# Will this change to a Trainium2 kernel pass its check?

The kernel runs 3 model parts in a row (pythia, gemma, granited) on the 8 cores of one Trainium2 chip. It is written with Tile and Bass and kept as a source tree under src/, which a build step joins into one file. The check builds it, runs it in the instruction-level simulator with the race detector on, and compares the outputs with a reference. The source before the change passes.

## The change

~~~diff
--- a/src/gemma/down.py
+++ b/src/gemma/down.py
@@ -10,7 +10,12 @@
 ORDER = [(r, g, j) for some in (range(6), (6, 7)) for g in range(NG) for r in some for j in range(3)]
 def product(k, t):
     z = k.bank("down", [P, COLS])
-    accumulate(k.nc, z[:], [(k.hid[t, g][:, r, j, :], k.w_down[9 * r + 3 * g + j]) for r, g, j in ORDER])
+    pairs = [(k.hid[t, g][:, r, j, :], k.w_down[9 * r + 3 * g + j]) for r, g, j in ORDER]
+    first = len(ORDER) // 3 if t == 2 else len(ORDER)
+    accumulate(k.nc, z[:], pairs[:first], last=first == len(ORDER))
+    if t == 2:
+        finish(k, 0)
+        accumulate(k.nc, z[:], pairs[first:], first=False)
     my_share(k, t, "z", z[:])
     k.last_part = times(k.nc, k.zg[t % 2][:], z[:], k.g_m2[:])
 def finish(k, t):
@@ -32,10 +37,10 @@
     for t in range(NT):
         product(k, t)
         share(k, t, "z")
-        if t:
+        if t == 0:
+            k.ex_hid.settle()
+        if t > 1:
             finish(k, t - 1)
-        else:
-            k.ex_hid.settle()
         yield
 def finish_last(k):
     finish(k, NT - 1)
--- a/src/gemma/heads.py
+++ b/src/gemma/heads.py
@@ -17,13 +17,13 @@
     for g, engine in enumerate(("dve", "act", "dve")):
         transpose_x(k, 0, (g,), engine)
     input_stats(k, 0)
-def first_pair(k):
+def first_keys(k):
     for g, engine in enumerate(("dve", "act", "dve")):
         transpose_x(k, 1, (g,), engine)
+    run(project_k(k, 0))
+def first_values(k):
     input_stats(k, 1)
     input_scale(k, 0)
-def k_and_v(k):
-    run(project_k(k, 0))
     k.rot0, k.rot1 = rotary_tables(k, 0), rotary_tables(k, 1)
     run(k.rot0, 1)
     run(project_v(k, 0))
--- a/src/schedule.py
+++ b/src/schedule.py
@@ -4,7 +4,7 @@
 from src.gemma import plan as gemma_plan
 from src.gemma.down import down, finish_last, next_rows, store_tile
 from src.gemma.gate_up import later_groups
-from src.gemma.heads import attention, first_pair, first_tile, k_and_v, open_kv, second_pair
+from src.gemma.heads import attention, first_keys, first_tile, first_values, open_kv, second_pair
 from src.gemma.middle import first_group, output_projections
 from src.granited import loads as granited_loads
 from src.granited import plan as granited_plan
@@ -39,10 +39,10 @@
     k.loads.advance()
     open_kv(k)
     first_tile(k)
+    first_keys(k)
     run(parts)
-    first_pair(k)
     k.loads.advance()
-    k_and_v(k)
+    first_values(k)
     p.sums.settle()
     second_pair(k)
     return k
@@ -62,11 +62,10 @@
     run(tiles, 1)
     run(steps, 1)
     k.loads.advance(g.last_part)
-    store_tile(g, 0)
     run(tiles, 1)
     run(steps)
     k.loads.advance(g.last_part)
-    store_tile(g, 1)
+    store_tile(g, 0)
     run(tiles)
     k.loads.advance(g.last_part)
     take_input(k, next_rows(g))
~~~

## Review

The diff moves the first projection of keys ahead of the rest of pythia_down in src/schedule.py, moves finish(0) later, into product(2) in src/gemma/down.py, and edits the store_tile calls. From the third file of the diff: in which order do the changed calls run, and what follows store_tile in the tail of the schedule?

~~~text
$ cat -n src/schedule.py | sed -n '1,80p'
1	from src.common.order import run
2	from src.common.relay import Relay
3	from src.gemma import loads as gemma_loads
4	from src.gemma import plan as gemma_plan
5	from src.gemma.down import down, finish_last, next_rows, store_tile
6	from src.gemma.gate_up import later_groups
7	from src.gemma.heads import attention, first_pair, first_tile, k_and_v, open_kv, second_pair
8	from src.gemma.middle import first_group, output_projections
9	from src.granited import loads as granited_loads
10	from src.granited import plan as granited_plan
11	from src.granited.config import LAYERS
12	from src.granited.consts import load_small
13	from src.granited.layers import behind_attention, first_attention, layer, prepare, take_input
14	from src.pythia import loads as pythia_loads
15	from src.pythia import plan as pythia_plan
16	from src.pythia.down import down as pythia_down
17	from src.pythia.head import head
18	from src.pythia.second import second
19	from src.pythia.up import up_beside_attention, up_rest
20	def pythia_stages(program, ins, out):
21	    k = pythia_plan.begin(program, ins, out)
22	    k.loads = pythia_loads.batches(k)
23	    k.loads.advance()
24	    head(k)
25	    second(k)
26	    k.loads.advance()
27	    up_beside_attention(k)
28	    up_rest(k)
29	    return k
30	def pythia_to_gemma(program, p, ins, out):
31	    parts = pythia_down(p)
32	    run(parts, 1)
33	    k = gemma_plan.begin(program, ins, out)
34	    k.loads = gemma_loads.batches(k)
35	    k.loads.advance()
36	    run(parts, 1)
37	    k.x = p.y
38	    gemma_plan.allocate_attention(k)
39	    k.loads.advance()
40	    open_kv(k)
41	    first_tile(k)
42	    run(parts)
43	    first_pair(k)
44	    k.loads.advance()
45	    k_and_v(k)
46	    p.sums.settle()
47	    second_pair(k)
48	    return k
49	def gemma_stages(k):
50	    last = attention(k)
51	    output_projections(k, last)
52	    first_group(k)
53	def gemma_to_granited(program, g, ins, out):
54	    k = granited_plan.begin(program, ins, out)
55	    k.loads, k.keys_relay = granited_loads.batches(k), Relay(k, "keys", ("pe", "dve", "act"))
56	    load_small(k)
57	    later_groups(g)
58	    tiles, steps = down(g), prepare(k)
59	    run(tiles, 1)
60	    k.loads.advance(g.last_part)
61	    run(steps, 1)
62	    run(tiles, 1)
63	    run(steps, 1)
64	    k.loads.advance(g.last_part)
65	    store_tile(g, 0)
66	    run(tiles, 1)
67	    run(steps)
68	    k.loads.advance(g.last_part)
69	    store_tile(g, 1)
70	    run(tiles)
71	    k.loads.advance(g.last_part)
72	    take_input(k, next_rows(g))
73	    k.behind_send[0, "mix"] = [lambda: finish_last(g)]
74	    k.behind_send[0, "x"], k.behind_send[1, "mix"] = [lambda: store_tile(g, 2)], [lambda: store_tile(g, 3)]
75	    behind_attention(k, 0, first_attention(k))
76	    g.ex_out.settle()
77	    return k
78	def schedule(program, ins, outs):
79	    p = pythia_stages(program, ins["pythia"], outs[0])
80	    g = pythia_to_gemma(program, p, ins["gemma"], outs[1])
~~~

Line 65 and line 69 hold store_tile for 0 and 1, lines 73-74 hold finish_last and the stores of 2 and 3; the diff leaves no call for tile 1 in this function. From the hunks on product and finish: what do finish and store_tile write and does anything else in src/gemma/down.py store tile 1?

~~~text
$ cat -n src/gemma/down.py | sed -n '1,75p'
1	from src.common.base import F32, P
2	from src.common.exchange import open_block, row_halves
3	from src.common.handover import store
4	from src.common.matmul import accumulate
5	from src.common.vector import add_scaled, times
6	from src.gemma.config import COLS, D, NG, NT
7	from src.gemma.consts import row_gain
8	from src.gemma.oproj import my_share, scale, share
9	from src.gemma.plan import allocate_down
10	ORDER = [(r, g, j) for some in (range(6), (6, 7)) for g in range(NG) for r in some for j in range(3)]
11	def product(k, t):
12	    z = k.bank("down", [P, COLS])
13	    accumulate(k.nc, z[:], [(k.hid[t, g][:, r, j, :], k.w_down[9 * r + 3 * g + j]) for r, g, j in ORDER])
14	    my_share(k, t, "z", z[:])
15	    k.last_part = times(k.nc, k.zg[t % 2][:], z[:], k.g_m2[:])
16	def finish(k, t):
17	    add_scaled(k.nc, k.out_mine[t][:], k.zg[t % 2][:], scale(k, t, "z"), k.x1[:, t, :])
18	    rows = k.out_rows[t]
19	    if t:
20	        k.ex_out.root(rows, k.out_mine[t][:], lambda rank: rows[:, rank, :])
21	    else:
22	        k.ex_out.all_gather(row_halves(lambda rank, part: rows[part, rank, :], k.out_mine[t]), rows, 32)
23	def store_tile(k, t):
24	    store(k, k.nc.sync, slice(P * t, P * t + P), slice(0, D), k.out_rows[t][:].rearrange("p r c -> p (r c)"))
25	def next_rows(k):
26	    return k.out_rows[0][0:32].rearrange("p r c -> p (r c)")[:, 0:2048]
27	def down(k):
28	    allocate_down(k)
29	    k.map.free("xs")
30	    k.g_m2 = row_gain(k, k.map.tile("xs", "g_m2", [P, COLS], F32), 1)
31	    k.ex_out = open_block(k, "gemma_out", [k.rows["z"], *k.out_rows], 2 * NT, 6)
32	    for t in range(NT):
33	        product(k, t)
34	        share(k, t, "z")
35	        if t:
36	            finish(k, t - 1)
37	        else:
38	            k.ex_hid.settle()
39	        yield
40	def finish_last(k):
41	    finish(k, NT - 1)
~~~

Lines 23-24 of down.py show store_tile writing one row block from out_rows[t], and no call to it inside down.py. The main hazard is a lost store of block 1; others are zg reuse, split accumulation and ex_out or semaphore order. Where in src/ are store_tile, accumulate, out_rows and behind_send named?

~~~text
$ grep -rnE 'store_tile|def accumulate|out_rows|behind_send|first_pair|k_and_v|last_part|ex_out' src
src/schedule.py:5:from src.gemma.down import down, finish_last, next_rows, store_tile
src/schedule.py:7:from src.gemma.heads import attention, first_pair, first_tile, k_and_v, open_kv, second_pair
src/schedule.py:43:    first_pair(k)
src/schedule.py:45:    k_and_v(k)
src/schedule.py:60:    k.loads.advance(g.last_part)
src/schedule.py:64:    k.loads.advance(g.last_part)
src/schedule.py:65:    store_tile(g, 0)
src/schedule.py:68:    k.loads.advance(g.last_part)
src/schedule.py:69:    store_tile(g, 1)
src/schedule.py:71:    k.loads.advance(g.last_part)
src/schedule.py:73:    k.behind_send[0, "mix"] = [lambda: finish_last(g)]
src/schedule.py:74:    k.behind_send[0, "x"], k.behind_send[1, "mix"] = [lambda: store_tile(g, 2)], [lambda: store_tile(g, 3)]
src/schedule.py:76:    g.ex_out.settle()
src/gemma/down.py:15:    k.last_part = times(k.nc, k.zg[t % 2][:], z[:], k.g_m2[:])
src/gemma/down.py:18:    rows = k.out_rows[t]
src/gemma/down.py:20:        k.ex_out.root(rows, k.out_mine[t][:], lambda rank: rows[:, rank, :])
src/gemma/down.py:22:        k.ex_out.all_gather(row_halves(lambda rank, part: rows[part, rank, :], k.out_mine[t]), rows, 32)
src/gemma/down.py:23:def store_tile(k, t):
src/gemma/down.py:24:    store(k, k.nc.sync, slice(P * t, P * t + P), slice(0, D), k.out_rows[t][:].rearrange("p r c -> p (r c)"))
src/gemma/down.py:26:    return k.out_rows[0][0:32].rearrange("p r c -> p (r c)")[:, 0:2048]
src/gemma/down.py:31:    k.ex_out = open_block(k, "gemma_out", [k.rows["z"], *k.out_rows], 2 * NT, 6)
src/gemma/plan.py:82:    k.out_rows = m.tiles("out", "out_rows", NT, [P, N_CORES, COLS])
src/gemma/loads.py:7:    k_and_v = [in_steps(k.wk, rows("w_k"), 6), in_steps(k.wv, rows("w_v"), 6)]
src/gemma/loads.py:8:    return [whole(k.ga_raw, k.ins["g_a"].rearrange("(p k) -> p k", p=P)), *k_and_v, in_steps(k.wq, rows("w_q"), 6)]
src/gemma/heads.py:20:def first_pair(k):
src/gemma/heads.py:25:def k_and_v(k):
src/gemma/oproj.py:16:    block = k.ex_out if n == "z" else k.ex_mix
src/common/matmul.py:2:def accumulate(nc, out, pairs, first=True, last=True, **how):
src/granited/plan.py:15:    m, c, k.streamed, k.behind_send = k.map, {}, {}, {}
src/granited/attention.py:10:    for step in k.behind_send.get((l, what), ()):
src/granited/residual.py:33:    k.out_rows = k.map.tile("rows", "out_rows", [BATCH, D])
src/granited/residual.py:34:    k.ex_rows = open_block(k, "granited_rows", [k.out_rows], 1, 1)
src/granited/residual.py:44:    k.ex_rows.root(k.out_rows, fin, lambda rank: k.out_rows[:, OWN * rank : OWN * rank + OWN])
src/granited/residual.py:45:    store(k, nc.sync, slice(0, BATCH), slice(0, D), k.out_rows[:])
~~~

The grep over src/ lists the store_tile calls at lines 65, 69 and 74 of src/schedule.py, so the changed source likely never stores block 1. Another hazard is project_k moved ahead of the advance at line 44 of src/schedule.py. From src/gemma/loads.py, named by the grep: which advance brings w_k?

~~~text
$ cat -n src/gemma/loads.py | sed -n '1,60p'
1	from functools import partial
2	from src.common.base import N_CORES, P
3	from src.common.stream import Batches, Load, in_steps, whole
4	from src.gemma.config import COLS
5	def projections(k):
6	    rows = lambda name: k.ins[name].rearrange("(p k) c -> p k c", p=P)
7	    k_and_v = [in_steps(k.wk, rows("w_k"), 6), in_steps(k.wv, rows("w_v"), 6)]
8	    return [whole(k.ga_raw, k.ins["g_a"].rearrange("(p k) -> p k", p=P)), *k_and_v, in_steps(k.wq, rows("w_q"), 6)]
9	def tables(k):
10	    parts = [(k.rot_raw[:, i, :, :], k.ins[n].rearrange("(t p) e -> p t e", p=P)) for i, n in enumerate(("cos", "sin"))]
11	    return [Load([k.rot_raw], parts)]
12	def small_gains(k):
13	    rows = [(k.g2_raw[:, i, :], k.ins[n].rearrange("(o c) -> o c", o=1)) for i, n in enumerate(("g_a2", "g_m2"))]
14	    main, rest = k.ins["g_m"][0:256], k.ins["g_m"][256:288]
15	    return [
16	        Load([k.g2_raw], rows),
17	        whole(k.gm_raw, main.rearrange("(p j) -> p j", j=2)),
18	        whole(k.gr_raw, rest.rearrange("(i j) -> i j", j=2)),
19	    ]
20	def output_weights(k):
21	    return [in_steps(k.wo, k.ins["w_o"].rearrange("(k p) c -> p k c", p=P), 2)]
22	def rest(k, name):
23	    w, pieces = k.w_rest[name], []
24	    for r in range(N_CORES):
25	        rows = k.ins[name][COLS * r + 256 : COLS * (r + 1), :].rearrange("(i j) c -> i j c", j=2)
26	        pieces.append((w[16 * r : 16 * r + 16, :, :], rows))
27	    return [Load([w], pieces)]
28	def main_rows(k, name, g, step):
29	    if (name, g) not in k.w_all:
30	        k.w_all[name, g] = k.map.tile(f"w{g}", f"{name}{g}", [P, 16, 384])
31	    w, cols = k.w_all[name, g], slice(384 * g, 384 * (g + 1))
32	    dst = w[:].rearrange("p (R j) c -> p R j c", j=2)
33	    src = k.ins[name].rearrange("(R q) c -> R q c", q=COLS)[:, 0:256, cols].rearrange("R (p j) c -> p R j c", j=2)
34	    pieces = [(r, j) for r in range(0, N_CORES, step) for j in range(2)]
35	    return [Load([w], [(dst[:, r : r + step, j, :], src[:, r : r + step, j, :]) for r, j in pieces])]
36	def down(k, region, count):
37	    k.map.free(region)
38	    rows, loads = k.ins["w_down"].rearrange("(n i p) c -> n p i c", p=P, i=2), []
39	    for _ in range(count):
40	        n = len(k.w_down) // 2
41	        w = k.map.tile(region, f"w_down{n}", [P, 2, COLS])
42	        k.w_down += [w[:, 0, :], w[:, 1, :]]
43	        loads.append(whole(w, rows[n]))
44	    return loads
45	def batches(k):
46	    gate_up = lambda g, step: [partial(main_rows, k, name, g, step) for name in ("w_gate", "w_up")]
47	    first = [partial(projections, k), partial(small_gains, k), partial(output_weights, k)]
48	    first += [partial(rest, k, "w_gate"), partial(rest, k, "w_up")]
49	    units = [partial(tables, k), *gate_up(0, 2), *gate_up(1, 8), *gate_up(2, 8)]
50	    units += [partial(down, k, *place) for place in (("wo", 8), ("w0", 21), ("down1", 7))]
51	    return Batches(k.stream, "gemma", first + units, (5, 1, 2, 2, 3, 1, 1))
~~~

Lines 45-51 of src/gemma/loads.py show projections, with w_k, inside the first batch of five, and tables in the second batch of one, so w_k is issued by line 35 of src/schedule.py. The hazard left is in src/gemma/heads.py, the second file of the diff: where do project_k, input_stats and input_scale run?

~~~text
$ cat -n src/gemma/heads.py | sed -n '1,75p'
1	from src.common.base import ACTF, P
2	from src.common.exchange import open_block
3	from src.common.handover import own_columns
4	from src.common.matmul import accumulate, transposed
5	from src.common.order import run
6	from src.common.softmax import exp_rows, masked_shift, scale_rows
7	from src.gemma.config import CAP, COLS, NT, SCORE
8	from src.gemma.consts import make_mask, one_plus
9	from src.gemma.qkv import (
10	    input_scale, input_stats, project_k, project_q, project_v, rotary_tables, rotate_k, transpose_x,
11	)
12	def open_kv(k):
13	    k.ex_kv = open_block(k, "gemma_kv", [*k.k_raw, *k.v], 4, 4)
14	def first_tile(k):
15	    k.nc.scalar.preload_act_table_set("exp_and_others")
16	    one_plus(k, k.ga, k.ga_raw[:])
17	    for g, engine in enumerate(("dve", "act", "dve")):
18	        transpose_x(k, 0, (g,), engine)
19	    input_stats(k, 0)
20	def first_pair(k):
21	    for g, engine in enumerate(("dve", "act", "dve")):
22	        transpose_x(k, 1, (g,), engine)
23	    input_stats(k, 1)
24	    input_scale(k, 0)
25	def k_and_v(k):
26	    run(project_k(k, 0))
27	    k.rot0, k.rot1 = rotary_tables(k, 0), rotary_tables(k, 1)
28	    run(k.rot0, 1)
29	    run(project_v(k, 0))
30	def second_pair(k):
31	    for t in (2, 3):
32	        transpose_x(k, t, (0, 1), "dve")
33	        transpose_x(k, t, (2,), "act")
34	        if t == 2:
35	            run(k.rot0)
36	    input_stats(k, 2)
37	    input_stats(k, 3)
38	    for t in range(NT):
39	        own_columns(k, k.xs[:, t, :], k.x[t], COLS)
40	    k.consts.build("ones_row", "ones32", "ident32")
41	    rotate_k(k, 0)
42	    run(project_k(k, 1))
43	    input_scale(k, 1)
44	    run(project_v(k, 1))
45	    run(k.rot1, 1)
46	def attend(k, t):
47	    nc, first = k.nc, max(t - 2, 0)
48	    keys = list(range(first, t + 1))
49	    n = P * len(keys)
50	    s = k.bank("scores", [P, n])
51	    for u in sorted({j // 2 for j in keys}):
52	        mine = [j for j in keys if j // 2 == u]
53	        lo, hi = mine[0], mine[-1] + 1
54	        cols = slice(P * (lo % 2), P * (lo % 2) + P * (hi - lo))
55	        pairs = [(k.qT[t][:, h, :], k.kT[u][:, h, cols]) for h in range(2)]
56	        accumulate(nc, s[:, P * (lo - first) : P * (hi - first)], pairs)
57	    b = k.att[t % 2]
58	    th, p, st = b["th"][:, 0:n], b["p"][:, 0:n], b["st"]
59	    nc.scalar.activation(out=th, in_=s[:], func=ACTF.Tanh, scale=SCORE)
60	    mask = k.mask[:, 3 - len(keys) :, :].rearrange("p a b -> p (a b)")
61	    masked_shift(nc, th, st[:, 0:1], th, mask, CAP)
62	    exp_rows(nc, p, th, st[:, 0:1], negated=True, total=st[:, 1:2])
63	    scale_rows(nc, p, p, st[:, 2:3], st[:, 1:2])
64	    yield
65	    ps = transposed(k, "probs", [P, len(keys), P], [p[:, P * i : P * i + P] for i in range(len(keys))])
66	    pT = b["pT"][:, 0:n].rearrange("p (a b) -> p a b", b=P)
67	    nc.vector.tensor_copy(pT, ps[:])
68	    yield
69	    mix = k.bank("mix", [P, 2, P])
70	    for h in range(2):
71	        accumulate(nc, mix[:, h, :], [(k.v[j // 2][:, h, j % 2, :], pT[:, i, :]) for i, j in enumerate(keys)])
72	    nc.scalar.copy(k.mix[t][:], mix[:])
73	    k.ex_mix.everyone(k.mixT[t][:], k.mix[t][:], "R p h q -> S p R h q")
74	def attention(k):
75	    k.nc.vector.memset(k.zeros[:], 0.0)
~~~

Lines 14-29 of src/gemma/heads.py show that first_keys would transpose k.x tile 1 and project before line 42 of src/schedule.py runs the rest of pythia_down, while k.x is p.y by line 37. From pythia_down, imported at line 16: is tile 1 of y written in the first two steps or only in the rest?

~~~text
$ cat -n src/pythia/down.py | sed -n '1,70p'
1	from src.common.base import N_CORES, P
2	from src.common.matmul import accumulate
3	from src.common.relay import Relay, bank_pipeline
4	from src.pythia.attention import owns_rest
5	from src.pythia.config import CW, NF, NT
6	from src.pythia.sums import add_and_share, last_residual, open_sums, residuals, store_rows, sum_last
7	def down_matmuls(k, ps, i, c0, w):
8	    nc = k.nc
9	    ts, cs = slice(i * P, (i + 1) * P), slice(c0, c0 + w)
10	    pairs = [(k.mixT[:, j, ts], k.w_o[j][:, cs]) for j in range(2)]
11	    pairs += [(k.hid[f][:, ts], k.w_down[f][:, cs]) for f in range(NF)]
12	    accumulate(nc, ps, pairs[:-1], last=False)
13	    for arm in nc.tensor.switch_core_id(n=128):
14	        if owns_rest(arm.logical % N_CORES, i):
15	            accumulate(nc, ps, [(k.mixR[:, ts], k.w_o[2][:, cs])], first=False, last=False)
16	    return accumulate(nc, ps, pairs[-1:], first=False)
17	def down_group(k, n, g, part):
18	    chunks = [(a, CW) for a in range(0, g.n * CW, CW)]
19	    if g is k.groups[-1]:
20	        a, w = chunks.pop()
21	        chunks += [(a, w // 2), (a + w // 2, w // 2)]
22	    banks = [k.bank("down", [P, CW]) for _ in range(2)]
23	    steps = [
24	        (
25	            lambda ps, a=a, w=w: down_matmuls(k, ps[:, 0:w], g.i, g.c0 + a, w), "act",
26	            lambda ps, a=a, w=w: k.nc.scalar.copy(part[:, a : a + w], ps[:, 0:w]), [part] * (a == chunks[-1][0]),
27	        )
28	        for a, w in chunks
29	    ]
30	    bank_pipeline(k.down_relay, f"down{n}", steps, banks, [*k.w_down, *k.w_o, k.mixT, k.mixR, *k.hid])
31	def down(k):
32	    k.down_relay = Relay(k, "down", ("pe", "act"))
33	    k.rest_block.settle()
34	    open_sums(k)
35	    residuals(k)
36	    last_residual(k)
37	    yield
38	    parts = []
39	    for n, g in enumerate(k.groups):
40	        region = f"part{min(n, NT - 1) % 2}"
41	        if n in (2, 3):
42	            k.sums.release(parts[n - 2])
43	            k.map.free(region)
44	        parts.append(k.map.tile(region, f"parts{n}", [P, g.n * CW]))
45	        down_group(k, n, g, parts[n])
46	        g.sums.send(parts[n])
47	        if n:
48	            add_and_share(k, k.groups[n - 1])
49	        if n > 1:
50	            store_rows(k, n - 2)
51	    yield
52	    sum_last(k)
53	    store_rows(k, NT - 1)
~~~

The same lines of src/gemma/heads.py name project_k, transpose_x, input_stats and input_scale from src/gemma/qkv.py at lines 9-11. From that file: does project_k read anything that input_stats of tile 1 or input_scale writes, what does it send, and which bank does it take?

~~~text
$ cat -n src/gemma/qkv.py | sed -n '1,75p'
1	from src.common.base import P
2	from src.common.matmul import accumulate, accumulating, transposed
3	from src.common.norms import gain, rstd_pow, square_sum
4	from src.common.vector import rotate, times
5	from src.gemma.config import D, EPS, KD, ROOT_D
6	def input_stats(k, t):
7	    square_sum(k.nc, k.x[t][:, 0:D], k.junk_x[:], ROOT_D, k.sx[:, t : t + 1])
8	def input_scale(k, u):
9	    two = slice(2 * u, 2 * u + 2)
10	    k.nc.gpsimd.tensor_scalar_add(k.sx_eps[:, two], k.sx[:, two], EPS)
11	    rstd_pow(k, k.ra[:, two], k.sx_eps[:, two])
12	def rotary_tables(k, u):
13	    nc = k.nc
14	    for i in range(2):
15	        for t in (2 * u, 2 * u + 1):
16	            gain(nc, "dve", k.rot[:, i, t, :], k.rot_raw[:, i, t, :], k.ra[:, t : t + 1])
17	    yield
18	    ps = transposed(k, "rot", [P, 4, P], [k.rot[:, i, 2 * u + t, :] for i in range(2) for t in range(2)])
19	    cos, sin = (ps[:, 2 * i : 2 * i + 2, :].rearrange("p t q -> p (t q)") for i in range(2))
20	    cols = slice(256 * u, 256 * u + 256)
21	    nc.vector.tensor_copy(k.cs[:, 0, cols], cos)
22	    nc.vector.tensor_copy(k.cs[:, 2, cols], sin)
23	    nc.vector.tensor_scalar_mul(k.cs[:, 1, cols], sin, -1.0)
24	def transpose_x(k, t, groups, engine):
25	    src = k.x[t][:, 0:D].rearrange("p (m k) -> p k m", k=KD)
26	    xT, cols = k.xT[t // 2], slice(P * (t % 2), P * (t % 2) + P)
27	    for g in groups:
28	        ps = transposed(k, "xT", [P, 6, P], [src[:, 6 * g + j, :] for j in range(6)])
29	        six = slice(6 * g, 6 * g + 6)
30	        if engine == "dve":
31	            times(k.nc, xT[:, six, cols], ps[:], k.ga[:, six].unsqueeze(2).to_broadcast([P, 6, P]))
32	            continue
33	        for j in range(6):
34	            gain(k.nc, engine, xT[:, 6 * g + j, cols], ps[:, j, :], k.ga[:, 6 * g + j : 6 * g + j + 1])
35	def project_k(k, u):
36	    ps = k.bank("k", [P, 256])
37	    yield from accumulating(k.nc, ps[:], [(k.wk[:, c, :], k.xT[u][:, c, :]) for c in range(KD)], (8,))
38	    k.nc.vector.tensor_copy(k.k_mine[u][:], ps[:])
39	    k.ex_kv.pair([k.k_raw[u][:, h, :] for h in range(2)], k.k_mine[u][:], k.k_raw[u])
40	def turn(k, out, raw, cols, scratch):
41	    cos, sins = k.cs[:, 0:1, cols].to_broadcast(list(raw.shape)), [k.cs[:, 1 + h, cols] for h in range(2)]
42	    rotate(k.nc.vector, out, raw, cos, sins, [t[:] for t in scratch], lambda t, h: t[:, h, :])
43	def rotate_k(k, u):
44	    turn(k, k.kT[u][:], k.k_raw[u][:], slice(256 * u, 256 * u + 256), k.tmp_k)
45	def project_v(k, u):
46	    ps = k.bank("v", [P, 2, P])
47	    for i in range(2):
48	        accumulate(k.nc, ps[:, i, :], [(k.xT[u][:, c, P * i : P * i + P], k.wv[:, c, :]) for c in range(KD)])
49	        if i == 0:
50	            yield
51	    for i in range(2):
52	        gain(k.nc, "act", k.v_mine[u][:, i, :], ps[:, i, :], k.ra[:, 2 * u + i : 2 * u + i + 1])
53	    k.ex_kv.pair([k.v[u][:, h, :, :] for h in range(2)], k.v_mine[u][:], k.v[u])
54	def project_q(k, t):
55	    ps, cols = k.bank("q", [P, 2, P]), slice(P * (t % 2), P * (t % 2) + P)
56	    for h in range(2):
57	        pairs = [(k.wq[:, c, P * h : P * h + P], k.xT[t // 2][:, c, cols]) for c in range(KD)]
58	        yield from accumulating(k.nc, ps[:, h, :], pairs, (8, 17)[: 2 - h])
59	    raw = k.q_raw[t % 2]
60	    k.nc.scalar.copy(raw[:], ps[:])
61	    turn(k, k.qT[t][:], raw[:], slice(P * t, P * t + P), k.tmp_q)
~~~

Lines 51-53 of src/pythia/down.py leave sum_last and the last store for the rest, and lines 35-39 of src/gemma/qkv.py read xT and wk, not sx or ra, then call ex_kv.pair. That exchange now precedes sum_last. From open_block at line 2 of src/gemma/down.py: which semaphores do blocks share, and what do pair and settle wait on?

~~~text
$ cat -n src/common/exchange.py | sed -n '1,80p'
1	import concourse.bass as bass
2	from src.common.base import GROUP, N_CORES
3	from src.common.routes import BY_XOR, TO_ROOT, arms, engines, route
4	RING = 59
5	class Exchange:
6	    def __init__(self, tc):
7	        self.tc, self.blocks = tc, []
8	def open_block(k, name, outs, arrivals, lanes):
9	    blocks = k.exchange.blocks
10	    blocks.append(Block(k.exchange.tc, name, outs, arrivals, lanes, first=not blocks))
11	    return blocks[-1]
12	class Block:
13	    def __init__(self, tc, name, outs, arrivals, lanes, first):
14	        self.tc = tc
15	        n = RING if first else arrivals + lanes
16	        self.block = tc.collective(replica_groups=GROUP, shared_outs=[o[:] for o in outs], sems=n, stream=name)
17	        self.cc = self.block.__enter__()
18	        slots = list(self.cc.sems)[n - arrivals - lanes :]
19	        self.arrivals, self.lanes = slots[:arrivals], slots[arrivals:]
20	        self.unread = []
21	        self.expected = {}
22	    def arrival(self):
23	        sem = self.arrivals.pop(0)
24	        self.expected[id(sem)] = 0
25	        return sem
26	    def landed(self, sem, acquire):
27	        return self.cc.wait_inc(sem, self.expected.pop(id(sem)), acquire=[a[:] for a in acquire])
28	    def _lane(self):
29	        lane = self.lanes.pop(0)
30	        self.lanes.append(lane)
31	        while any(u[0] is lane for u in self.unread):
32	            self.settle_oldest()
33	        return lane
34	    def settle_oldest(self):
35	        lane = self.unread[0][0]
36	        mine = [u for u in self.unread if u[0] is lane]
37	        self.unread = [u for u in self.unread if u[0] is not lane]
38	        count = sum(u[1] for u in mine)
39	        sources = [source for u in mine for source in u[2]]
40	        self.cc.wait_inc(lane, count, acquire_for_writing=sources, block_collective=True)
41	    def settle(self, keep=0):
42	        while len(self.unread) > keep:
43	            self.settle_oldest()
44	    def release(self, tile):
45	        while any(source.tensor.name == tile[:].tensor.name for u in self.unread for source in u[2]):
46	            self.settle_oldest()
47	    def _sent(self, lane, count, sources):
48	        if self.block is not None:
49	            self.block.__exit__(None, None, None)
50	            self.block = None
51	        self.unread.append((lane, count, sources))
52	    def broadcast(self, dst, src, to=None, **pattern):
53	        arrived, lane = to or self.arrivals.pop(0), self._lane()
54	        inc = self.cc.remote_dma_broadcast_einops(dst, src, remote_sem=arrived, local_sem=lane, **pattern)
55	        self._sent(lane, self.tc.nc.gpsimd.remote_dma_broadcast_local_sem_inc, [src])
56	        if to is None:
57	            self.cc.wait_inc(arrived, inc, acquire=[dst])
58	        else:
59	            self.expected[id(to)] += inc
60	    def everyone(self, dst, src, pattern):
61	        self.broadcast(dst, src, repeat=pattern)
62	    def direct(self, sends, landing, packets=None):
63	        arrived, lane = self.arrivals.pop(0), self._lane()
64	        due, sent = [], set()
65	        for rank, chip in arms(self.tc):
66	            due = due or arriving(sends, chip)
67	            mine = [(route(chip[rank], chip[to], mask), chip[to], dst, src) for to, mask, dst, src in sends(rank, chip)]
68	            self.cc.remote_dma_fused([transfer(*one, arrived, packets) for one in mine], local_sem=lane)
69	            sent.add(sum(engines(mask) for mask, *_ in mine))
70	            if len(set(due)) > 1 and due[rank]:
71	                self.cc.wait_inc(arrived, due[rank], acquire=[landing[:]])
72	        (count,) = sent
73	        self._sent(lane, count, [src for *_, src in mine])
74	        if len(set(due)) == 1:
75	            self.cc.wait_inc(arrived, due[0], acquire=[landing[:]])
76	    def to_mate(self, dst, src, landing):
77	        self.direct(lambda rank, chip: [(rank ^ 1, None, dst(rank), src(rank))], landing)
78	    def pair(self, slots, src, landing):
79	        two = lambda rank: ((rank ^ 1, 0x00FF), (rank, 0xFF00))
80	        self.direct(lambda rank, chip: [(to, mask, slots[rank & 1], src) for to, mask in two(rank)], landing)
~~~

Lines 22-57 of src/common/exchange.py show arrivals popped in call order, lanes reused with a settle, and the block exited at its first send. The changed loop keeps share 0, share 1, finish 0, share 2 in order. From the import at line 8 of src/gemma/down.py: do scale, my_share and share use the tensor engine, banks or tiles that collide with the opened sum of tile 2?

~~~text
$ cat -n src/gemma/oproj.py | sed -n '1,50p'
1	from src.common.base import P
2	from src.common.matmul import accumulating, transposed
3	from src.common.norms import gain, rstd_pow, square_sum
4	from src.common.vector import add_scaled, times
5	from src.gemma.config import COLS, EPS, ROOT_D
6	MEANS = "yxz"
7	def my_share(k, t, n, values):
8	    i = MEANS.index(n)
9	    square_sum(k.nc, values, k.junk[:, 0 : values.shape[1]], ROOT_D, k.tok[t]["mine"][:, i : i + 1])
10	def share(k, t, n):
11	    nc, i = k.nc, MEANS.index(n)
12	    ps = k.bank("row", [1, P])
13	    nc.tensor.matmul(ps[:], k.tok[t]["mine"][:, i : i + 1], k.consts.ident32[:], start=True, stop=True)
14	    row = k.row[n][32 * t : 32 * t + 1, :]
15	    nc.scalar.copy(row, ps[:])
16	    block = k.ex_out if n == "z" else k.ex_mix
17	    block.everyone(k.rows[n][32 * t : 32 * t + 8, :], row, "R p q -> S (R p) q")
18	def output_projection(k, t):
19	    y = k.bank("y", [P, COLS])
20	    yield from accumulating(k.nc, y[:], [(k.mixT[t][:, i // 2, i % 2, :], k.wo[:, i, :]) for i in range(16)], (7,))
21	    my_share(k, t, "y", y[:])
22	    times(k.nc, k.yg[t][:], y[:], k.g_a2[:])
23	def scale(k, t, n):
24	    nc, eight = k.nc, slice(32 * t, 32 * t + 8)
25	    ps = k.bank("mean_" + n, [P, 1])
26	    nc.tensor.matmul(ps[:], k.rows[n][eight, :], k.consts.ones32[eight, 0:1], start=True, stop=True)
27	    r = k.tok[t]["r"][:, 2 * MEANS.index(n) : 2 * MEANS.index(n) + 2]
28	    nc.vector.tensor_scalar_add(r[:, 0:1], ps[:], EPS)
29	    rstd_pow(k, r[:, 1:2], r[:, 0:1])
30	    return r[:, 1:2]
31	def residual(k, t):
32	    r = scale(k, t, "y")
33	    add_scaled(k.nc, k.x1[:, t, :], k.yg[t][:], r, k.xs[:, t, :])
34	    my_share(k, t, "x", k.x1[:, t, :])
35	def mlp_input(k, t):
36	    nc = k.nc
37	    main = k.x1[:, t, 0:256].rearrange("p (m j) -> p j m", j=2)
38	    rest = k.x1[:, t, 256:288].rearrange("p (m j) -> p j m", j=2)
39	    ps = transposed(k, "x1T", [P, 2, P], [main[:, j, :] for j in range(2)])
40	    ps_rest = transposed(k, "x1T", [16, 2, P], [rest[:, j, :] for j in range(2)])
41	    a, b = k.x1T[t]
42	    for j in range(2):
43	        gain(nc, "dve", a[:, j, :], ps[:, j, :], k.gm[:, j : j + 1])
44	    k.ex_h.everyone(k.h_main[t][:].rearrange("p (R j) q -> p R j q", j=2), a[:], "R p j q -> S p R j q")
45	    for j in range(2):
46	        k.last_x1T = nc.vector.tensor_scalar_mul(b[:, j, :], ps_rest[:, j, :], k.gr[:, j : j + 1])
47	    k.ex_h.everyone(k.h_rest[t][:], b[:], "R i j q -> S (R i) j q")
48	def mlp_scale(k, t):
49	    r = scale(k, t, "x")
50	    gain(k.nc, "dve", k.diag[:], k.consts.ident32[:], r)
~~~

The block exit at lines 48-50 and the lane order at lines 28-33 of src/common/exchange.py may matter for ex_kv.pair running before sum_last, which line 6 of src/pythia/down.py imports from src/pythia/sums.py. Which tiles does sum_last write, and which block does it send on?

~~~text
$ cat -n src/pythia/sums.py | sed -n '1,80p'
1	from types import SimpleNamespace
2	from concourse import bass
3	from src.common.base import ALU, F32, N_CORES, P
4	from src.common.exchange import open_block
5	from src.common.handover import share_tokens, store
6	from src.common.reduce import TOKENS, ColumnSums, TokenSums
7	from src.pythia.config import CW, D, NT, OT
8	GROUPS = [(0, 0, 5), (1, 0, 5), (2, 0, 5), (NT - 1, 0, 3), (NT - 1, 3 * CW, 2)]
9	def open_sums(k):
10	    m = k.map
11	    k.groups = [SimpleNamespace(i=i, c0=c0, n=n, w=n * CW // N_CORES) for i, c0, n in GROUPS]
12	    *groups, last = k.groups
13	    k.y = m.tiles("y", "y", NT, [P, D])
14	    k.scratch = m.tile("sum", "sum", [P, 4, OT], F32)
15	    for n, g in enumerate(groups):
16	        g.recv, g.mine = m.tile("recv", f"recv{n}", [P, N_CORES, g.w]), m.tile("sum", f"mine{n}", [P, g.w])
17	    last.recv, last.mine = (m.tile(region, f"{region}_last", [P, last.n * CW]) for region in ("recv", "spare"))
18	    k.sums = open_block(k, "pythia_sums", [g.recv for g in k.groups] + k.y, 2 * len(k.groups), 6)
19	    for g in groups:
20	        g.sums = ColumnSums(k.sums, g.recv)
21	    last.sums = TokenSums(k, k.sums, last.recv, "res")
22	def cols(g):
23	    return slice(g.c0, g.c0 + g.n * CW)
24	def add_and_share(k, g):
25	    g.sums.add(k.nc, k.scratch, g.res, g.mine[:])
26	    g.sums.share(g.mine, k.y[g.i], g.c0)
27	def store_rows(k, i):
28	    store(k, k.nc.sync, slice(i * P, (i + 1) * P), slice(0, D), k.y[i][:])
29	def sum_last(k):
30	    g = k.groups[-1]
31	    g.sums.sum("sums", k.xlast, g.mine)
32	    share_tokens(k.sums, k.y[g.i][:, cols(g)], g.mine[0:TOKENS, :])
33	def residuals(k):
34	    nc, groups, rank = k.nc, k.groups[:-1], k.rank(k.nc.sync)
35	    own, at = lambda g: bass.ds(rank * g.w + g.c0, g.w), 0
36	    kinds = [groups[0], *groups[NT - 1 :]]
37	    total = sum(g.w for g in kinds)
38	    b16, bsum = k.map.tile("res", "b16", [P, 2, total]), k.map.tile("spare", "bsum", [P, total], F32)
39	    for g in kinds:
40	        g.bias = slice(at, at + g.w)
41	        for j, name in enumerate(("b_o", "b_down")):
42	            k.stream.beside(nc.sync, b16[:, j, g.bias], k.ins[name][own(g)].partition_broadcast(P))
43	        at += g.w
44	    nc.gpsimd.tensor_tensor(out=bsum[:], in0=b16[:, 0], in1=b16[:, 1], op=ALU.add)
45	    total, at = sum(g.w for g in groups), 0
46	    x16, xres = k.map.tile("res", "x16", [P, total]), k.map.tile("res", "xres", [P, total], F32)
47	    for g in groups:
48	        mine, bias = slice(at, at + g.w), (groups[0] if g.i < NT - 1 else g).bias
49	        g.res = xres[:, mine]
50	        k.stream.beside(nc.sync, x16[:, mine], k.ins["x"][g.i * P : (g.i + 1) * P, own(g)])
51	        nc.gpsimd.tensor_tensor(out=g.res, in0=x16[:, mine], in1=bsum[:, bias], op=ALU.add)
52	        at += g.w
53	def last_residual(k):
54	    nc, g = k.nc, k.groups[-1]
55	    k.xlast = [k.map.tile(region, "xlast_" + region, [P, CW]) for region in ("late", "res")]
56	    rows = bass.ds(k.rank(nc.sync) * TOKENS + g.i * P, TOKENS)
57	    for n, half in enumerate(k.xlast):
58	        nc.vector.memset(half[:], 0.0)
59	        at = slice(g.c0 + n * CW, g.c0 + (n + 1) * CW)
60	        k.stream.beside(nc.sync, half[0:TOKENS, :], k.ins["x"][rows, at])
61	        for j, name in enumerate(("b_o", "b_down")):
62	            k.stream.beside(nc.sync, half[32 + j : 33 + j, :], k.ins[name][at].unsqueeze(0))
~~~

Lines 29-32 of src/pythia/sums.py write y of the last group, with tile index NT - 1 by line 8, and lines 23-30 of src/gemma/oproj.py show scale taking a mean_z bank and a matmul, which now lies inside the open sum of the down bank. From src/gemma/plan.py: where lie k_raw and k_mine?

~~~text
$ cat -n src/gemma/plan.py | sed -n '1,80p'
1	from src.common.arena import Map
2	from src.common.base import F32, N_CORES, P
3	from src.common.layer import Layer
4	from src.gemma.config import COLS, D, HD, KD, NG, NT, T
5	def begin(program, ins, out):
6	    k = Layer(program, Map(program.arena, "gemma"), ins, out)
7	    m, k.w_down, k.hid = k.map, [], {}
8	    k.ga_raw = m.tile("first", "ga_raw", [P, KD])
9	    k.g2_raw = m.tile("first", "g2_raw", [1, 2, COLS])
10	    k.gm_raw = m.tile("first", "gm_raw", [P, 2])
11	    k.gr_raw = m.tile("first", "gr_raw", [16, 2])
12	    k.junk = m.tile("first", "junk", [P, COLS])
13	    k.sx, k.sx_eps, k.ra = (m.tile("first", name, [P, NT], F32) for name in ("sx", "sx_eps", "ra"))
14	    k.ga = m.tile("first", "ga", [P, KD], F32)
15	    k.xs = m.tile("xs", "xs", [P, NT, COLS])
16	    k.wq = m.tile("w_qkv", "wq", [P, KD, HD])
17	    k.wk = m.tile("w_qkv", "wk", [P, KD, P])
18	    k.wv = m.tile("w_qkv", "wv", [P, KD, P])
19	    k.wo = m.tile("wo", "wo", [P, 16, COLS])
20	    k.w_rest = {name: m.tile("wr", f"{name}_rest", [P, 2, k.ins[name].shape[1]]) for name in ("w_gate", "w_up")}
21	    k.w_all = {(name, 0): m.tile("w0", f"{name}0", [P, 16, 384]) for name in ("w_gate", "w_up")}
22	    return k
23	def allocate_attention(k):
24	    m = k.map
25	    k.xT = [m.tile(name, name, [P, KD, 256]) for name in ("xT0", "xT1")]
26	    k.k_raw = m.tiles("qkv", "k_raw", 2, [P, 2, 256])
27	    k.v = m.tiles("qkv", "v", 2, [P, 2, 2, P])
28	    k.kT = m.tiles("qkv", "kT", 2, [P, 2, 256])
29	    k.rot_raw = m.tile("qkv", "rot_raw", [P, 2, NT, P])
30	    k.cs = m.tile("qkv", "cs", [P, 3, T])
31	    k.rot = m.tile("qkv", "rot", [P, 2, NT, P])
32	    k.tmp_k = m.tiles("qkv", "tmp_k", 2, [P, 2, 256])
33	    k.tmp_q = m.tiles("qkv", "tmp_q", 2, [P, 2, P])
34	    k.q_raw = m.tiles("qkv", "q_raw", 2, [P, 2, P])
35	    k.k_mine = m.tiles("q", "k_mine", 2, [P, 256])
36	    k.v_mine = m.tiles("q", "v_mine", 2, [P, 2, P])
37	    k.qT = m.tiles("q", "qT", NT, [P, 2, P])
38	    k.mix = m.tiles("q", "mix", NT, [P, 2, P])
39	    k.mixT = m.tiles("mixT", "mixT", NT, [P, N_CORES, 2, P])
40	    k.junk_x = m.tile("att", "junk_x", [P, D])
41	    k.mask = m.tile("low", "mask", [P, 3, P])
42	    k.att = [
43	        {
44	            "th": m.tile("att", f"th{i}", [P, 384], F32),
45	            "p": m.tile("att", f"p{i}", [P, 384]),
46	            "pT": m.tile("att", f"pT{i}", [P, 384]),
47	            "st": m.tile("low", f"st{i}", [P, 8], F32),
48	        }
49	        for i in range(2)
50	    ]
51	    k.row = {n: m.tile("low", f"row_{n}", [P, P], F32) for n in "yx"}
52	    k.rows = {n: m.tile("low", f"rows_{n}", [P, P], F32) for n in "yx"}
53	    k.zeros = m.tile("low", "zeros", [P, 256])
54	def allocate_mlp(k):
55	    m = k.map
56	    k.g_a2 = m.tile("low", "g_a2", [P, COLS], F32)
57	    k.yg = m.tiles("w2", "yg", NT, [P, COLS], F32)
58	    k.h_main = m.tiles("h2", "h_main", NT, [P, 16, P])
59	    k.h_rest = m.tiles("h2", "h_rest", NT, [P, 2, P])
60	    k.tok = [
61	        {
62	            "mine": m.tile("tok", f"mine{t}", [P, 8], F32),
63	            "r": m.tile("tok", f"r{t}", [P, 8], F32),
64	        }
65	        for t in range(NT)
66	    ]
67	    k.x1 = m.tile("x1", "x1", [P, NT, COLS])
68	    k.x1T = [(m.tile("x1T", f"x1T{t}", [P, 2, P]), m.tile("x1T", f"x1r{t}", [16, 2, P])) for t in range(NT)]
69	    k.r2 = m.tile("mlp", "r2", [P, NT, P], F32)
70	    k.diag = m.tile("low", "diag", [P, P], F32)
71	    gate = m.tile("mlp", "gate", [P, 3, P], F32)
72	    gelu, up = m.tiles("mlp", "gelu", 2, [P, 3, P]), m.tiles("mlp", "up", 1, [P, 3, P])
73	    up.append(m.tile("low", "up1", [P, 3, P]))
74	    k.gu = [{"gate": gate, "gelu": gelu[i], "up": up[i]} for i in range(2)]
75	    k.hid_mine = m.tiles("mlp", "hid_mine", 3, [P, 3, P])
76	def allocate_hidden(k, tiles):
77	    for t in tiles:
78	        for g in range(NG):
79	            k.hid[t, g] = k.map.tile(f"hid{t}", f"hid{t}{g}", [P, N_CORES, 3, P])
80	def allocate_down(k):
~~~

Lines 5-79 of src/gemma/plan.py show the regions qkv, q, xT0 and xT1 for the attention tiles, but not the bank slots, nor the earlier occupants of qkv. The open sum of tile 2 in the down bank is the heavier risk for scale in finish(0). From k.bank in down.py and oproj.py: where are bank slots and tags declared, and do mean_z and down share one?

~~~text
$ grep -rnE 'def bank|mean_|"down":|\bdown=|"down",|psum|bufs|PSUM|def accumulat|"qkv"|"q":' src
src/main.py:12:        tc.sbuf_pool(name="sbuf", bufs=1) as sbuf,
src/main.py:13:        tc.psum_pool(name="psum", bufs=1) as psum,
src/main.py:16:        schedule(Program(tc, sbuf, psum), by_layer, outs)
src/pythia/down.py:22:    banks = [k.bank("down", [P, CW]) for _ in range(2)]
src/pythia/down.py:32:    k.down_relay = Relay(k, "down", ("pe", "act"))
src/pythia/qkv.py:6:    k.qkv[i] = [k.bank("qkv", [P, 3, 2, HD]) for _ in range(2)]
src/gemma/down.py:12:    z = k.bank("down", [P, COLS])
src/gemma/plan.py:26:    k.k_raw = m.tiles("qkv", "k_raw", 2, [P, 2, 256])
src/gemma/plan.py:27:    k.v = m.tiles("qkv", "v", 2, [P, 2, 2, P])
src/gemma/plan.py:28:    k.kT = m.tiles("qkv", "kT", 2, [P, 2, 256])
src/gemma/plan.py:29:    k.rot_raw = m.tile("qkv", "rot_raw", [P, 2, NT, P])
src/gemma/plan.py:30:    k.cs = m.tile("qkv", "cs", [P, 3, T])
src/gemma/plan.py:31:    k.rot = m.tile("qkv", "rot", [P, 2, NT, P])
src/gemma/plan.py:32:    k.tmp_k = m.tiles("qkv", "tmp_k", 2, [P, 2, 256])
src/gemma/plan.py:33:    k.tmp_q = m.tiles("qkv", "tmp_q", 2, [P, 2, P])
src/gemma/plan.py:34:    k.q_raw = m.tiles("qkv", "q_raw", 2, [P, 2, P])
src/gemma/oproj.py:25:    ps = k.bank("mean_" + n, [P, 1])
src/common/layer.py:6:    def __init__(self, tc, sbuf, psum):
src/common/layer.py:8:        self.arena, self.stream, self.exchange = Arena(sbuf, psum), Stream(tc), Exchange(tc)
src/common/arena.py:12:    def __init__(self, sbuf, psum):
src/common/arena.py:14:        self.sbuf, self.psum, self.made = sbuf, psum, 0
src/common/arena.py:15:    def bank(self, n, shape, dtype=F32, name="ps"):
src/common/arena.py:17:        return self.psum.tile(list(shape), dtype, name=f"{name}_{self.made}", offset=n * BANK_BYTES)
src/common/arena.py:47:    def bank(self, use, shape, dtype=F32):
src/common/relay.py:24:def bank_pipeline(relay, name, steps, banks, read, emptied_read=()):
src/common/plan.py:64:        "warm": (3,), "ga": (6,), "rot": (2,), "norm": (4, 5, 6, 7), "norm3": (6, 7, 6), "qkv": (0, 1, 2, 3, 4, 5),
src/common/plan.py:66:        "up": (4, 5, 0, 1), "down": (0, 1, 2, 3), "sums": (4, 5),
src/common/plan.py:69:        "xT": (0, 1, 6), "k": (2,), "v": (3,), "rot": (7,), "q": (4, 5), "scores": (6,), "probs": (1,), "mix": (7,),
src/common/plan.py:70:        "gain": (7, 2), "warm": (4, 5, 5, 5), "row": (1,), "y": (2, 3), "mean_y": (0,), "mean_x": (6,), "x1T": (0, 7),
src/common/plan.py:71:        "r2": (6,), "unit": (4, 5, 2, 3), "unit_relay": (2, 3, 4, 5, 0, 1), "down": (6, 7), "mean_z": (0,),
src/common/matmul.py:2:def accumulate(nc, out, pairs, first=True, last=True, **how):
src/common/matmul.py:9:def accumulating(nc, out, pairs, pauses=()):
src/granited/norm.py:32:def mean_square(k, parts, spread):
src/granited/mlp.py:7:from src.granited.norm import gram, mean_square, rstd, scaled_input, small
src/granited/mlp.py:22:    gu, ms = gate_up(k, xg, of(k, l, "wgu0", "wgu1", "wgu2", "wgu3"), lambda: mean_square(k, parts, spread))
src/granited/attention.py:8:from src.granited.norm import gram, mean_square, rstd, scaled_input, small
src/granited/attention.py:46:    ps, ms = qkv_matmuls(k, xg, wq, wkv, lambda: mean_square(k, parts, c["ones"][:]))
src/granited/attention.py:48:    qkv = act(k, "qkv", [128, 3, BATCH])
src/granited/attention.py:78:        apart(k.tc, odd, even, "one PSUM bank, but different quadrants")
~~~

Lines 69-71 of src/common/plan.py put k in bank 2, down in banks 6 and 7, mean_z in bank 0 and row in bank 1, so scale does not take the bank of the open sum of tile 2. Still open are the earlier occupants of the qkv and q regions and the body of accumulate. The missing store of block 1 decides: does the check report wrong values?

## Verdict

1. The change moves finish(0) into the sum of tile 2, moves project_k(0) ahead of sum_last, and edits the store_tile calls.
2. Split sum: down has banks 6 and 7, mean_z bank 0 (src/common/plan.py:71), so scale takes no bank of the open sum. The code of accumulate with first and last was not read. finish(0) reads zg[0] before product(2) rewrites it (src/gemma/down.py:15-17).
3. Exchange order stays share 0, share 1, finish 0, share 2, so arrivals pop in the old order (src/common/exchange.py:52-57).
4. Early keys: w_k is in the first batch (src/gemma/loads.py:45-51). project_k reads wk and xT, not sx or ra (src/gemma/qkv.py:35-39). The rest of pythia_down writes y of tile NT - 1 (src/pythia/sums.py:8, 29-32), and tile 1 is transposed. Bank k is 2. Earlier occupants of regions qkv and q were not read; this hazard is open, weighed as less likely.
5. Stores: the grep over src/ gives store_tile at src/schedule.py:65, 69 and 74. The diff deletes line 65's call and turns line 69's call for tile 1 into one for tile 0. Line 74 stores tiles 2 and 3. No call stores tile 1, and store_tile writes rows P*t to P*t+P (src/gemma/down.py:24).
6. This weighs most: rows of block 1 of the Gemma output stay unwritten, so the comparison likely fails with wrong values. Their initial content was not read.

Forecast: wrong values.

## The check

~~~text
tile_stack_pythia_gemma_granited.py: 50 modules, 2481 lines
Relative error of output 0 in the simulator: 3.905e-03
Relative error of output 1 in the simulator: 4.972e-01
Relative error of output 2 in the simulator: 7.908e-03
E   AssertionError: relative error 4.971764e-01 > 2e-2 in output 1
E   assert 0.4971763948643955 < 0.02
1 failed
~~~

## Finding the cause

The output names output 1, relative error 4.972e-01, while outputs 0 and 2 pass; this fits one of the NT blocks left unstored. From the changed hunk of src/schedule.py: what order of tiles, stores and loads does the tail now have, and does any line store block 1?

~~~text
$ cat -n src/schedule.py | sed -n '53,84p'
53	def gemma_to_granited(program, g, ins, out):
54	    k = granited_plan.begin(program, ins, out)
55	    k.loads, k.keys_relay = granited_loads.batches(k), Relay(k, "keys", ("pe", "dve", "act"))
56	    load_small(k)
57	    later_groups(g)
58	    tiles, steps = down(g), prepare(k)
59	    run(tiles, 1)
60	    k.loads.advance(g.last_part)
61	    run(steps, 1)
62	    run(tiles, 1)
63	    run(steps, 1)
64	    k.loads.advance(g.last_part)
65	    run(tiles, 1)
66	    run(steps)
67	    k.loads.advance(g.last_part)
68	    store_tile(g, 0)
69	    run(tiles)
70	    k.loads.advance(g.last_part)
71	    take_input(k, next_rows(g))
72	    k.behind_send[0, "mix"] = [lambda: finish_last(g)]
73	    k.behind_send[0, "x"], k.behind_send[1, "mix"] = [lambda: store_tile(g, 2)], [lambda: store_tile(g, 3)]
74	    behind_attention(k, 0, first_attention(k))
75	    g.ex_out.settle()
76	    return k
77	def schedule(program, ins, outs):
78	    p = pythia_stages(program, ins["pythia"], outs[0])
79	    g = pythia_to_gemma(program, p, ins["gemma"], outs[1])
80	    gemma_stages(g)
81	    r = gemma_to_granited(program, g, ins["granited"], outs[2])
82	    for n in range(1, LAYERS):
83	        layer(r, n)
84	    for block in (r.ex, r.ex_rows):
~~~

The store of down.py line 24 calls store from src/common/handover.py, imported at line 3 of src/gemma/down.py. Does that function issue one DMA on the given queue, and does it take a semaphore that two consecutive stores would share?

~~~text
$ grep -rnE 'def |dma|sem|queue|out\[' src/common/handover.py
2:def store(k, queue, rows, cols, tile):
3:    queue.dma_start(out=k.out[rows, cols], in_=tile, cond=k.rank(queue) == 0)
4:def own_columns(k, dst, rows, width):
6:def share_tokens(block, rows, mine):
~~~

The changed loop and product of src/gemma/down.py decide when finish(1) runs relative to the stores. After which resumption of the generator is out_rows[1] gathered, so that a store of block 1 follows its gather in program order?

~~~text
$ cat -n src/gemma/down.py | sed -n '10,48p'
10	ORDER = [(r, g, j) for some in (range(6), (6, 7)) for g in range(NG) for r in some for j in range(3)]
11	def product(k, t):
12	    z = k.bank("down", [P, COLS])
13	    pairs = [(k.hid[t, g][:, r, j, :], k.w_down[9 * r + 3 * g + j]) for r, g, j in ORDER]
14	    first = len(ORDER) // 3 if t == 2 else len(ORDER)
15	    accumulate(k.nc, z[:], pairs[:first], last=first == len(ORDER))
16	    if t == 2:
17	        finish(k, 0)
18	        accumulate(k.nc, z[:], pairs[first:], first=False)
19	    my_share(k, t, "z", z[:])
20	    k.last_part = times(k.nc, k.zg[t % 2][:], z[:], k.g_m2[:])
21	def finish(k, t):
22	    add_scaled(k.nc, k.out_mine[t][:], k.zg[t % 2][:], scale(k, t, "z"), k.x1[:, t, :])
23	    rows = k.out_rows[t]
24	    if t:
25	        k.ex_out.root(rows, k.out_mine[t][:], lambda rank: rows[:, rank, :])
26	    else:
27	        k.ex_out.all_gather(row_halves(lambda rank, part: rows[part, rank, :], k.out_mine[t]), rows, 32)
28	def store_tile(k, t):
29	    store(k, k.nc.sync, slice(P * t, P * t + P), slice(0, D), k.out_rows[t][:].rearrange("p r c -> p (r c)"))
30	def next_rows(k):
31	    return k.out_rows[0][0:32].rearrange("p r c -> p (r c)")[:, 0:2048]
32	def down(k):
33	    allocate_down(k)
34	    k.map.free("xs")
35	    k.g_m2 = row_gain(k, k.map.tile("xs", "g_m2", [P, COLS], F32), 1)
36	    k.ex_out = open_block(k, "gemma_out", [k.rows["z"], *k.out_rows], 2 * NT, 6)
37	    for t in range(NT):
38	        product(k, t)
39	        share(k, t, "z")
40	        if t == 0:
41	            k.ex_hid.settle()
42	        if t > 1:
43	            finish(k, t - 1)
44	        yield
45	def finish_last(k):
46	    finish(k, NT - 1)
~~~

Lines 65-73 of src/schedule.py store blocks 0, 2 and 3, and none of these lines stores block 1. Line 3 of src/common/handover.py issues one dma_start with no semaphore argument, and down.py lines 42-44 gather tile 1 in the third resumption. Does one added store cure output 1?

The message names output 1, the Gemma output, with relative error 0.497 against a limit of 0.02, while outputs 0 and 2 pass. store_tile in src/gemma/down.py (lines 28-29) writes rows P*t to P*t+P of that output. In the changed src/schedule.py it is called for tile 0 at line 68 and, through behind_send, for tiles 2 and 3 at line 73. The change removed the call for tile 0 after the second resumption of down, because finish(0) moved into product(2), and turned the call for tile 1 after the third resumption into tile 0. The gather of tile 1 still runs in finish(1) at line 43 of down.py, but nothing copies out_rows[1] to the output, so one of four blocks is missing.

~~~diff
--- a/src/schedule.py
+++ b/src/schedule.py
@@ -66,6 +66,7 @@
     run(steps)
     k.loads.advance(g.last_part)
     store_tile(g, 0)
+    store_tile(g, 1)
     run(tiles)
     k.loads.advance(g.last_part)
     take_input(k, next_rows(g))
~~~

The check will likely pass. Block 1 is stored after the third resumption, in which finish(1) has gathered it, as in the source before the change. Output 1 likely falls to an error well below 2e-2, and outputs 0 and 2 likely keep 3.905e-03 and 7.908e-03.

~~~text
tile_stack_pythia_gemma_granited.py: 50 modules, 2482 lines
Relative error of output 0 in the simulator: 3.905e-03
Relative error of output 1 in the simulator: 6.765e-03
Relative error of output 2 in the simulator: 7.908e-03
1 passed
~~~

## Why

In src/schedule.py the change deleted the call store_tile(g, 0) and turned store_tile(g, 1) into a call for tile 0, while behind_send still stores tiles 2 and 3. finish(1) in src/gemma/down.py still sent tile 1 through ex_out.root into out_rows[1], but no call copied that tile to rows P to 2P of the Gemma output. The run failed with relative error 4.972e-01 in output 1, against a limit of 2e-2. Adding store_tile(g, 1) after store_tile(g, 0) was the one edit; output 1 then fell to 6.765e-03 and the check passed, with the split sum and the earlier keys still in place. In these runs, the sources with a store_tile call for each of the four tiles passed, and the one without the call for tile 1 failed.

Read before the verdict: src/schedule.py:1-80, src/gemma/down.py:1-75, src/gemma/loads.py:1-60, src/gemma/heads.py:1-75, src/pythia/down.py:1-70, src/gemma/qkv.py:1-75, src/common/exchange.py:1-80, src/gemma/oproj.py:1-50, src/pythia/sums.py:1-80, src/gemma/plan.py:1-80.
